# Will this change to a Trainium2 kernel pass its check?

The kernel runs 4 model parts in a row (eva02, gmlpl, whispd, pythia410) on the 8 cores of one Trainium2 chip. It is written with Tile and Bass and kept as a source tree under src/, which a build step joins into one file. The check builds it, runs it in the instruction-level simulator with the race detector on, and compares the outputs with a reference. The source before the change passes.

## The change

~~~diff
--- a/src/common/shared_stats.py
+++ b/src/common/shared_stats.py
@@ -6,9 +6,11 @@
     n = st.shape[1] * STATS
     ps = env.arena.bank(bank, 128, n)
     wait(nc.tensor, ready, free)
-    wait(nc.vector, s.pe(nc.tensor.transpose(ps, st[:].rearrange("p n s -> p (n s)"), k.ident32[:])))
+    turned = s.pe(nc.tensor.transpose(ps, st[:].rearrange("p n s -> p (n s)"), k.ident32[:]))
+    s.keep(turned, st, k.ident32)
+    wait(nc.vector, turned)
     t = s.dve(nc.vector.tensor_copy(rows[:], ps))
-    s.keep(t, rows, st)
+    s.keep(t, rows)
     return t
 def collect(env, s, k, everyone, mv, n, bank, eps, free=None):
     nc = env.nc
--- a/src/eva02/ffn.py
+++ b/src/eva02/ffn.py
@@ -25,6 +25,7 @@
         st = s.dve(nc.vector.bn_stats(out=w.hst[:, i, :], in_=w.hid[:, i, :]))
         if between and i in between:
             between[i](s)
+    s.keep(st, w.hid, w.hst)
     s.keep(t, w.ht, p.wgu, p.bgu, k.ones)
     return st, used
 def norm_hidden(env, s, p, k, w, mv_ready, banks, free=None):
--- a/src/whispd/cross_attention.py
+++ b/src/whispd/cross_attention.py
@@ -78,7 +78,7 @@
     t = s.pe(tr)
     wait(nc.vector, t)
     u = s.dve(nc.vector.tensor_copy(p.cmixt[:], ps))
-    s.keep(t, p.cmix)
+    s.keep(t, p.cmix, k.ident)
     s.keep(u, env.arena.pairs[bank // 2])
     return u
 
--- a/src/whispd/self_attention.py
+++ b/src/whispd/self_attention.py
@@ -17,7 +17,7 @@
     t = s.pe(mm)
     wait(nc.scalar, t)
     values = s.act(nc.scalar.copy(p.v[:], ps))
-    s.keep(t, p.ht, p.wqkv)
+    s.keep(t, p.ht, p.wqkv, p.bv, k.ones)
     return keys, queries, values
 def attend(env, s, p, k, keys, queries, values):
     nc, a = env.nc, env.arena
~~~

## Review

The change splits a keep call in shared_stats.py, adds one in ffn.py and lists more tiles in calls of cross_attention.py and self_attention.py. The first question is where keep is defined.

~~~text
$ grep -rnE 'def keep|def wait|class .*:|def (pe|dve|act|close|release)\b' src
src/gmlpl/plan.py:6:class Plan:
src/gmlpl/plan.py:29:class Wave:
src/common/norm.py:11:class NormBuffers:
src/common/section.py:3:class Line:
src/common/section.py:19:def wait(engine, *ticks):
src/common/section.py:26:class Section:
src/common/section.py:42:    def pe(self, inst):
src/common/section.py:44:    def act(self, inst):
src/common/section.py:46:    def dve(self, inst):
src/common/section.py:52:    def keep(self, ticks, *tensors):
src/common/arena.py:7:class Zone:
src/common/arena.py:22:class Arena:
src/common/stream.py:2:class Stream:
src/common/constants.py:5:class Constants:
src/common/columns.py:3:class Columns:
src/common/env.py:7:class Env:
src/common/exchange.py:6:class Meeting:
src/whispd/plan.py:5:class Plan:
src/whispd/cross_attention.py:52:    def dve(inst):
src/pythia410/plan.py:5:class Plan:
src/build.py:43:class Module:
src/eva02/front.py:27:class Tables:
src/eva02/front.py:97:class Rotation:
src/eva02/plan.py:5:class Plan:
src/eva02/plan.py:43:class Wave:
src/eva02/attention.py:10:class Pipeline:
~~~

The grep showed keep at line 52 of src/common/section.py, inside class Section. What does keep record, and what does a Section do with it when it ends?

~~~text
$ cat -n src/common/section.py | sed -n '1,80p'
1	from collections import namedtuple
2	Tick = namedtuple("Tick", "line n")
3	class Line:
4	    def __init__(self, tc, name, step=1):
5	        self.sem, self.step, self.n = tc.alloc_semaphore(name), step, 0
6	    def mark(self, inst):
7	        inst.then_inc(self.sem, self.step)
8	        self.n += self.step
9	        return Tick(self, self.n)
10	    @property
11	    def now(self):
12	        return Tick(self, self.n)
13	def flat(ticks):
14	    for t in ticks:
15	        if isinstance(t, (list, tuple)) and not isinstance(t, Tick):
16	            yield from flat(t)
17	        elif t is not None:
18	            yield t
19	def wait(engine, *ticks):
20	    top = {}
21	    for t in flat(ticks):
22	        if t.n > top.get(t.line, 0):
23	            top[t.line] = t.n
24	    for line, n in top.items():
25	        engine.wait_ge(line.sem, n)
26	class Section:
27	    def __init__(self, env, name):
28	        self.env, self.name, self.done = env, name, {}
29	        self.lines = env.lines
30	    def __enter__(self):
31	        for line in self.lines.values():
32	            line.n = 0
33	        self.guard = self.env.tc.tile_critical(name=self.name, done=self.done)
34	        self.guard.__enter__()
35	        return self
36	    def __exit__(self, *error):
37	        if error[0] is None:
38	            for line in self.lines.values():
39	                if line.n:
40	                    self.done.setdefault((line.sem, line.n), [])
41	        return self.guard.__exit__(*error)
42	    def pe(self, inst):
43	        return self.lines["pe"].mark(inst)
44	    def act(self, inst):
45	        return self.lines["act"].mark(inst)
46	    def dve(self, inst):
47	        return self.lines["dve"].mark(inst)
48	    def pool(self, inst):
49	        return self.lines["pool"].mark(inst)
50	    def now(self, name):
51	        return self.lines[name].now
52	    def keep(self, ticks, *tensors):
53	        for tick in flat([ticks]):
54	            if tick.n:
55	                self.done.setdefault((tick.line.sem, tick.n), []).extend(t[:] for t in tensors)
~~~

section.py lines 52 to 55 append tile views to the done dictionary under a semaphore and count, and line 33 passes it to tile_critical. What does the whole of src/common/shared_stats.py do with st, rows, ident32 and the tick returned?

~~~text
$ cat -n src/common/shared_stats.py | sed -n '1,70p'
1	from src.common.norm import STATS
2	from src.common.rsqrt import rsqrt
3	from src.common.section import wait
4	def turn_out(env, s, k, st, rows, bank, ready, free=None):
5	    nc = env.nc
6	    n = st.shape[1] * STATS
7	    ps = env.arena.bank(bank, 128, n)
8	    wait(nc.tensor, ready, free)
9	    wait(nc.vector, s.pe(nc.tensor.transpose(ps, st[:].rearrange("p n s -> p (n s)"), k.ident32[:])))
10	    t = s.dve(nc.vector.tensor_copy(rows[:], ps))
11	    s.keep(t, rows, st)
12	    return t
13	def collect(env, s, k, everyone, mv, n, bank, eps, free=None):
14	    nc = env.nc
15	    cols = n * STATS
16	    ps = env.arena.bank(bank, 8 * cols).rearrange("p (r s) -> p r s", r=8)
17	    wait(nc.tensor, free)
18	    for r in range(8):
19	        tr = nc.tensor.transpose(ps[:, r, :], everyone[:, r, :], k.ident32[:cols, :cols])
20	    t = s.pe(tr)
21	    s.keep(t, everyone, k.ident32)
22	    wait(nc.vector, t)
23	    for i in range(n):
24	        t = s.dve(nc.vector.bn_aggr(out=mv[:, i, :], in_=ps[:, :, i * STATS:(i + 1) * STATS]))
25	    done = rsqrt(env, s, mv[:, :, 1], eps, k.newton[:, 0, :n], k.newton[:, 1, :n], t)
26	    s.keep(done, k.newton)
27	    return t, done
~~~

turn_out keeps st and rows at the vector tick before the change. In src/eva02/ffn.py, which tick does st hold at the new keep, and which engines write w.hid and w.hst?

~~~text
$ cat -n src/eva02/ffn.py | sed -n '1,80p'
1	from concourse.mybir import AluOpType as Alu
2	from concourse.mybir import ActivationFunctionType as Act
3	from src.common.section import wait
4	from src.eva02 import config as c
5	def gate_up(env, s, p, k, w, ready, pairs, free=None, between=None):
6	    nc, a = env.nc, env.arena
7	    used = []
8	    for i in range(w.n):
9	        ps = a.pair(pairs[i % 2], c.FF)
10	        wait(nc.tensor, free if i < 2 else used[i - 2])
11	        for g in range(2):
12	            nc.tensor.matmul(ps[:, g, :], lhsT=k.ones[:], rhs=p.bgu[:, g, :], start=True, stop=False)
13	        for kt in range(c.KT):
14	            wait(nc.tensor, ready[kt] if i == 0 else None)
15	            for g in range(2):
16	                mm = nc.tensor.matmul(ps[:, g, :], lhsT=w.ht[:, kt, i * 128:(i + 1) * 128], rhs=p.wgu[:, kt, g, :], start=False, stop=kt == c.KT - 1)
17	        t = s.pe(mm)
18	        wait(nc.scalar, t)
19	        silu = s.act(nc.scalar.activation(out=p.silu[i % 2][:], in_=ps[:, 0, :], func=Act.Silu))
20	        wait(nc.vector, silu)
21	        hid = s.dve(nc.vector.tensor_tensor(out=w.hid[:, i, :], in0=ps[:, 1, :], in1=p.silu[i % 2][:], op=Alu.mult))
22	        used.append(hid)
23	        s.keep(hid, a.pairs[pairs[i % 2]], p.silu[i % 2])
24	        wait(nc.vector, hid)
25	        st = s.dve(nc.vector.bn_stats(out=w.hst[:, i, :], in_=w.hid[:, i, :]))
26	        if between and i in between:
27	            between[i](s)
28	    s.keep(t, w.ht, p.wgu, p.bgu, k.ones)
29	    return st, used
30	def norm_hidden(env, s, p, k, w, mv_ready, banks, free=None):
31	    nc, a = env.nc, env.arena
32	    wait(nc.vector, mv_ready)
33	    for i in range(w.n):
34	        t = s.dve(nc.vector.tensor_scalar(out=w.hid[:, i, :], in0=w.hid[:, i, :], scalar1=w.mv[:, i, 0:1], scalar2=w.mv[:, i, 1:2], op0=Alu.subtract, op1=Alu.mult))
35	    s.keep(t, w.mv)
36	    wait(nc.tensor, t, free)
37	    ready = []
38	    for j in range(c.FFK):
39	        ps = a.bank16(banks[j], w.n * 128, c.FFW)
40	        for i in range(w.n):
41	            tr = nc.tensor.transpose(ps[:, i * 128:(i + 1) * 128], w.hid[:, i, j * c.FFW:(j + 1) * c.FFW], k.ident[:])
42	        t = s.pe(tr)
43	        if j == 1:
44	            wait(nc.scalar, t)
45	            ready.append(s.act(nc.scalar.activation(out=w.hidt[:, j, :], in_=ps, func=Act.Identity, scale=p.cols("g_hid", j), bias=p.cols("b_hid", j))))
46	        else:
47	            wait(nc.vector, t)
48	            ready.append(s.dve(nc.vector.tensor_scalar(out=w.hidt[:, j, :], in0=ps, scalar1=p.cols("g_hid", j), scalar2=p.cols("b_hid", j), op0=Alu.mult, op1=Alu.add)))
49	    s.keep(t, w.hid)
50	    s.keep(ready, w.hidt, *[a.pairs[i] for i in sorted({b // 2 for b in banks})])
51	    return ready
52	def down_partial(env, s, p, w, ready, pairs, free=None):
53	    nc, a = env.nc, env.arena
54	    used = []
55	    for i in range(w.n):
56	        ps = a.pair(pairs[i % 2])
57	        wait(nc.tensor, free if i < 2 else used[i - 2], ready if i == 0 else None)
58	        for h in range(2):
59	            for j in range(c.FFK):
60	                mm = nc.tensor.matmul(ps[:, h, :], lhsT=w.hidt[:, j, i * 128:(i + 1) * 128], rhs=p.wdown[:, j, h * 512:(h + 1) * 512], start=j == 0, stop=j == c.FFK - 1)
61	        t = s.pe(mm)
62	        wait(nc.vector, t)
63	        x = s.dve(nc.vector.tensor_copy(w.part[:, i, 0:512], ps[:, 0, :]))
64	        wait(nc.scalar, t)
65	        y = s.act(nc.scalar.copy(w.part[:, i, 512:1024], ps[:, 1, :]))
66	        used.append([x, y])
67	        s.keep([x, y], a.pairs[pairs[i % 2]])
68	    s.keep(used[-1], w.part)
69	    s.keep(t, w.hidt, p.wdown)
70	    return used
~~~

ffn.py line 25 makes st a vector tick from bn_stats into w.hst. The keep call adds tile views under a key of done, so what a release means lies in the library and its pages. Which lines of the docs describe tile_critical and its done argument?

~~~text
$ grep -rnE 'tile_critical|\bdone\b' docs
(library or docs, not printed)
~~~

The docs grep pointed to docs/trainium-docs/programming-models/02-tile.md lines 118 to 160. What does a list under a done key promise, and what happens for a tile left out?

~~~text
$ cat -n docs/trainium-docs/programming-models/02-tile.md | sed -n '116,176p'
(library or docs, not printed)
~~~

02-tile.md, read from line 116, says a section given done keeps its drains, with a warning, if a tensor the context writes is left out, and that listed values must be true. The four hunks list such tensors, so drains may vanish: reads or overwrites after these sections then rest on listed ticks. The self_attention.py hunk adds p.bv and k.ones to the keep at the matrix tick t. Which instructions read p.bv and k.ones in that function, and at which tick do the last reads end?

~~~text
$ cat -n src/whispd/self_attention.py | sed -n '1,70p'
1	from concourse import bass
2	from concourse.mybir import AluOpType as Alu
3	from concourse.mybir import ActivationFunctionType as Act
4	from src.common.env import AX
5	from src.common.section import wait
6	from src.whispd import config as c
7	from src.whispd.block import heads_t
8	def project(env, s, p, k, ready, free=None):
9	    nc, a = env.nc, env.arena
10	    keys = heads_t(env, s, p, p.kt, p.wqkv[:, :, 0, :], p.ht, (0, 1), "b_k", ready=ready, free=free)
11	    mine = bass.ds(env.rank_on(nc.vector) // 4 * c.HALF, c.HALF)
12	    queries = heads_t(env, s, p, p.q, p.wqkv[:, :, 1, :], p.ht, (2, 3), "b_q", 0.125, cols=mine)
13	    ps = a.bank(6, c.COLS, c.T)
14	    nc.tensor.matmul(ps, lhsT=k.ones[:, :c.T], rhs=p.bv[:, 0, :], start=True, stop=False)
15	    for kt in range(c.KT):
16	        mm = nc.tensor.matmul(ps, lhsT=p.ht[:, kt, :], rhs=p.wqkv[:, kt, 2, :], start=False, stop=kt == c.KT - 1)
17	    t = s.pe(mm)
18	    wait(nc.scalar, t)
19	    values = s.act(nc.scalar.copy(p.v[:], ps))
20	    s.keep(t, p.ht, p.wqkv)
21	    return keys, queries, values
22	def attend(env, s, p, k, keys, queries, values):
23	    nc, a = env.nc, env.arena
24	    banks = [a.bank(h, c.T, c.HALF) for h in range(c.HEADS)]
25	    scored = []
26	    for h in range(c.HEADS):
27	        g, r = c.head_rows(h)
28	        wait(nc.tensor, keys, queries)
29	        nc.tensor.matmul(banks[h], lhsT=k.half[:], rhs=p.mask[:], start=True, stop=False)
30	        scored.append(s.pe(nc.tensor.matmul(banks[h], lhsT=p.q[g][r:r + 64, :c.HALF], rhs=p.kt[g][r:r + 64, :], start=False, stop=True)))
31	    neg, tot = p.neg[:c.HALF, :], p.sum[:c.HALF, :]
32	    wait(nc.vector, scored[1])
33	    t01 = s.dve(nc.vector.tensor_reduce(out=neg[:, 0:2], in_=a.pair(0, c.T, c.HALF), axis=AX.X, op=Alu.max, negate=True))
34	    wait(nc.vector, scored[2])
35	    t2 = s.dve(nc.vector.tensor_reduce(out=neg[:, 2:3], in_=banks[2], axis=AX.X, op=Alu.max, negate=True))
36	    for h in range(c.HEADS):
37	        wait(nc.scalar, t2 if h == 2 else t01)
38	        e = s.act(nc.scalar.activation(out=p.p[:, h, :], in_=banks[h], func=Act.Exp, bias=neg[:, h:h + 1], accum_out=tot[:, h:h + 1]))
39	    pt = a.bank16(4, c.HEADS * c.HALF, c.T).rearrange("p (h t) -> p h t", h=c.HEADS)
40	    wait(nc.tensor, e)
41	    for h in range(c.HEADS):
42	        tr = nc.tensor.transpose(pt[:, h, :], p.p[:, h, :], k.ident[:c.HALF, :c.HALF])
43	    t = s.pe(tr)
44	    wait(nc.vector, t)
45	    copied = s.dve(nc.vector.tensor_copy(p.pt[:], pt))
46	    r = s.dve(nc.vector.reciprocal(tot, tot))
47	    wait(nc.tensor, copied, values)
48	    out = a.bank(7, c.COLS, c.HALF).rearrange("p (h e) -> p h e", h=c.HEADS)
49	    for h in range(c.HEADS):
50	        mm = nc.tensor.matmul(out[:, h, :], lhsT=p.pt[:, h, :], rhs=p.v[:, h * 64:(h + 1) * 64], start=True, stop=True)
51	    t = s.pe(mm)
52	    wait(nc.vector, t, r)
53	    done = s.dve(nc.vector.tensor_tensor(out=p.mix[:].rearrange("p (h e) -> p h e", h=c.HEADS), in0=out, in1=tot.unsqueeze(2).to_broadcast([c.HALF, c.HEADS, 64]), op=Alu.mult))
54	    s.keep(t, k.half, p.mask, *p.q, *p.kt, p.v, p.p, p.pt, k.ident)
55	    s.keep(done, p.mix, p.neg, p.sum, *a.pairs)
56	    return done
57	def turn_mix(env, s, p, k, bank, free=None):
58	    nc = env.nc
59	    ps = env.arena.bank16(bank, c.KT * c.T).rearrange("p (k h t) -> p k h t", k=c.KT, h=2)
60	    rows = p.mg[:].rearrange("p (h j) f -> p h (j f)", h=2)
61	    wait(nc.tensor, free)
62	    for half in range(2):
63	        for kt in range(c.KT):
64	            tr = nc.tensor.transpose(ps[:, kt, half, :], rows[:, half, kt * 128:(kt + 1) * 128], k.ident[:c.HALF, :c.HALF])
65	    t = s.pe(tr)
66	    wait(nc.vector, t)
67	    u = s.dve(nc.vector.tensor_copy(p.mixt[:].rearrange("p k (h t) -> p k h t", h=2), ps))
68	    s.keep(t, p.mg, k.ident)
69	    s.keep(u, env.arena.pairs[bank // 2])
70	    return u
~~~

Whether each section is complete without drains needs every keep and its section. Which lines in src/ open sections or call the changed functions and their callbacks?

~~~text
$ grep -rnE 'Section\(env|between|self_attention\.|cross_attention\.|steps\.[a-z_]+\(|no_gpsimd|strict_bb|keepalive|clobber' src
src/gmlpl/steps.py:8:    with Section(env, "gmlp_ahead") as s:
src/gmlpl/steps.py:14:    with Section(env, f"gmlp_enter_{wave}") as s:
src/gmlpl/steps.py:19:    with Section(env, f"gmlp_in_{wave}") as s:
src/gmlpl/steps.py:29:    with Section(env, f"gmlp_mix_{wave}") as s:
src/gmlpl/steps.py:44:    with Section(env, f"gmlp_out_{wave}") as s:
src/schedule.py:66:        eva.gate(env, k, e, "b", between={1: finish_a})
src/whispd/steps.py:11:    with Section(env, "whisp_source_k") as s:
src/whispd/steps.py:21:    with Section(env, "whisp_source_v") as s:
src/whispd/steps.py:24:    with Section(env, "whisp_enter") as s:
src/whispd/steps.py:27:    with Section(env, "whisp_self") as s:
src/whispd/steps.py:32:        got = self_attention.project(env, s, p, k, ready)
src/whispd/steps.py:33:        self_attention.attend(env, s, p, k, *got)
src/whispd/steps.py:36:    with Section(env, "whisp_cross") as s:
src/whispd/steps.py:37:        u = self_attention.turn_mix(env, s, p, k, 7)
src/whispd/steps.py:46:        cross_attention.attend(env, s, p, k, [qs, low])
src/whispd/steps.py:49:    with Section(env, "whisp_join") as s:
src/whispd/steps.py:50:        t = cross_attention.join(env, s, p)
src/whispd/steps.py:51:        u = cross_attention.turn_mix(env, s, p, k, 4, t)
src/whispd/steps.py:60:    with Section(env, "whisp_ffn") as s:
src/whispd/steps.py:68:    with Section(env, "whisp_out") as s:
src/pythia410/steps.py:5:    with Section(env, f"pythia_keys_{chunks[0]}") as s:
src/pythia410/steps.py:8:    with Section(env, "pythia_in") as s:
src/pythia410/steps.py:20:    with Section(env, "pythia_out") as s:
src/eva02/steps.py:11:    with Section(env, "eva_front") as s:
src/eva02/steps.py:45:    with Section(env, f"eva_attend_{wave}") as s:
src/eva02/steps.py:54:    with Section(env, f"eva_own_{wave}") as s:
src/eva02/steps.py:56:def gate(env, k, p, wave, idle=0, between=None):
src/eva02/steps.py:58:    with Section(env, f"eva_gate_{wave}") as s:
src/eva02/steps.py:62:        st, used = ffn.gate_up(env, s, p, k, w, ready, (0, 1), between=between)
src/eva02/steps.py:67:    with Section(env, f"eva_down_{wave}") as s:
src/eva02/steps.py:76:    with Section(env, f"eva_out_{wave}") as s:
src/eva02/ffn.py:5:def gate_up(env, s, p, k, w, ready, pairs, free=None, between=None):
src/eva02/ffn.py:26:        if between and i in between:
src/eva02/ffn.py:27:            between[i](s)
~~~

whisp_self and whisp_join (lines 27 and 49 of whispd/steps.py) hold the two whispd hunks. What else do those sections read, write and keep, so that the drains depend on the new keeps alone?

~~~text
$ cat -n src/whispd/steps.py | sed -n '1,80p'
1	from src.common.norm import row_norm
2	from src.common.own import sum_rows
3	from src.common.section import Section, wait
4	from src.whispd import config as c
5	from src.whispd import cross_attention, enter, ffn, self_attention, source
6	from src.whispd.block import back, heads_t, norm_sum, turn
7	TO_OWNERS = "R (S a) n -> S (R a) n"
8	TO_ALL = "R a n -> S (R a) n"
9	def source_keys(env, k, p):
10	    pairs = env.arena.pairs
11	    with Section(env, "whisp_source_k") as s:
12	        t = p.cols.turn(env, k.ident, s)
13	        s.keep(t, pairs[3], p.cols.cols)
14	        done = source.turn_memory(env, s, p, k, (4, 5))
15	        ks = source.keys(env, s, p, (0, 1), [done, t], done)
16	        s.keep(done[-2:], pairs[2])
17	        s.keep(done, p.memt)
18	        s.keep(ks, p.cols.cols)
19	        s.keep(s.now("pe"), p.wckv)
20	def source_values(env, k, p):
21	    with Section(env, "whisp_source_v") as s:
22	        source.values(env, s, p, k, (4, 5))
23	def enter_rows(env, k, p, bias, pair):
24	    with Section(env, "whisp_enter") as s:
25	        enter.own_rows(env, s, p, k, bias, pair)
26	def self_attend(env, k, p):
27	    with Section(env, "whisp_self") as s:
28	        t = row_norm(env, s, [p.ln[0]], [(p.xb[:], p.xn[:], None)], c.EPS)
29	        s.keep(t, p.xb)
30	        ready = turn(env, s, p, k, p.xn, p.ht, (4, 6), "g_a", "b_a", t)
31	        s.keep(ready, p.xn)
32	        got = self_attention.project(env, s, p, k, ready)
33	        self_attention.attend(env, s, p, k, *got)
34	def cross_attend(env, k, p):
35	    a = env.arena
36	    with Section(env, "whisp_cross") as s:
37	        u = self_attention.turn_mix(env, s, p, k, 7)
38	        ps = a.pair(0, 384, c.T)
39	        ticks = back(env, s, k, ps, c.T, p.mixt, p.wo, p.brow[0], [(k.ident[:c.T, :c.T], p.xb)], u)
40	        s.keep(ticks[-1], p.mixt, p.wo, p.brow[0], p.xb, k.ones)
41	        t, low = norm_sum(env, s, p.ln[1], ps, ticks, p.hi, p.lo, p.xn)
42	        ready = turn(env, s, p, k, p.xn, p.ht, (4, 6), "g_c", "b_c", t)
43	        s.keep(ready, p.xn)
44	        qs = heads_t(env, s, p, p.q, p.wcq, p.ht, (2, 3), "b_cq", 0.125, ready=ready)
45	        s.keep(s.now("pe"), p.wcq, p.ht)
46	        cross_attention.attend(env, s, p, k, [qs, low])
47	def join(env, k, p):
48	    a = env.arena
49	    with Section(env, "whisp_join") as s:
50	        t = cross_attention.join(env, s, p)
51	        u = cross_attention.turn_mix(env, s, p, k, 4, t)
52	        ps = a.pair(0, 384, c.OWN)
53	        mine = k.own[c.OWN][:]
54	        ticks = back(env, s, k, ps, c.OWN, p.cmixt, p.wco, p.brow[1], [(mine, p.hi), (mine, p.lo)], u)
55	        s.keep(ticks[-1], p.cmixt, p.wco, p.brow[1], p.hi, p.lo, k.own[c.OWN], k.ones)
56	        t, low = norm_sum(env, s, p.ln[2], ps, ticks, p.oh, p.ol, p.xn2)
57	        s.keep(t, p.xn2)
58	        s.keep(low, a.pairs[0])
59	def feed_forward(env, k, p):
60	    with Section(env, "whisp_ffn") as s:
61	        ready = turn(env, s, p, k, p.xn, p.ht, (4, 6), "g_m", "b_m", None)
62	        s.keep(s.now("pe"), p.xn)
63	        hid = ffn.up(env, s, p, (0, 1, 2), ready)
64	        ffn.down_partial(env, s, p, 3, hid, ready)
65	        s.keep(hid, env.arena.pairs[0], env.arena.pairs[1])
66	def finish(env, k, p):
67	    nc, a = env.nc, env.arena
68	    with Section(env, "whisp_out") as s:
69	        ps = a.pair(0, 384, c.OWN)
70	        eye = k.ident[:c.OWN, :c.OWN]
71	        ticks = sum_rows(env, s, k, ps, p.land, c.OWN, 1, c.OWN, bias=p.brow[2][:], residual=[(eye, p.oh), (eye, p.ol)])
72	        s.keep(ticks[-1], p.land, p.oh, p.ol, p.brow[2], k.picks[c.OWN][0], k.ident, k.ones)
73	        wait(nc.vector, ticks[0])
74	        x = s.dve(nc.vector.tensor_copy(p.y2own[:, 0:384], ps[:, 0, :]))
75	        wait(nc.scalar, ticks[1])
76	        y = s.act(nc.scalar.copy(p.y2own[:, 384:768], ps[:, 1, :]))
77	        s.keep([x, y], p.y2own, a.pairs[0])
78	def store(env, p):
79	    env.nc.sync.dma_start(out=env.outs[2][:, :], in_=p.y[:])
~~~

whisp_self and whisp_join call turn, heads_t, back and norm_sum of src/whispd/block.py, and whisp_join keeps pair 0 at the tick low alone. Which engines read pair 0 there, and does low follow all of those reads?

~~~text
$ cat -n src/whispd/block.py | sed -n '1,80p'
1	from concourse.mybir import AluOpType as Alu
2	from concourse.mybir import ActivationFunctionType as Act
3	from src.common.norm import row_apply, row_stats
4	from src.common.section import wait
5	from src.whispd import config as c
6	def halves(t):
7	    return t.rearrange("p (h n) -> p h n", h=2)
8	def turn(env, s, p, k, src, dst, banks, gain, bias, ready, free=None):
9	    nc, rows = env.nc, src.shape[0]
10	    wait(nc.tensor, ready, free)
11	    out = []
12	    for kts, bank, on_act in ((tuple(kt for kt in range(c.KT) if kt not in c.ON_ACT), banks[0], False), (c.ON_ACT, banks[1], True)):
13	        ps = env.arena.bank16(bank, len(kts) * rows).rearrange("p (k r) -> p k r", r=rows)
14	        for i, kt in enumerate(kts):
15	            tr = nc.tensor.transpose(ps[:, i, :], src[:, kt * 128:(kt + 1) * 128], k.ident[:rows, :rows])
16	        t = s.pe(tr)
17	        wait(nc.scalar if on_act else nc.vector, t)
18	        for i, kt in enumerate(kts):
19	            if on_act:
20	                u = s.act(nc.scalar.activation(out=dst[:, kt, :], in_=ps[:, i, :], func=Act.Identity, scale=p.cols(gain, kt), bias=p.cols(bias, kt)))
21	            else:
22	                u = s.dve(nc.vector.tensor_scalar(out=dst[:, kt, :], in0=ps[:, i, :], scalar1=p.cols(gain, kt), scalar2=p.cols(bias, kt), op0=Alu.mult, op1=Alu.add))
23	            out.append(u)
24	        s.keep(u, env.arena.pairs[bank // 2], p.cols.cols)
25	    s.keep(t, k.ident)
26	    return out
27	def norm_sum(env, s, buf, ps, ticks, hi, lo, xn):
28	    nc = env.nc
29	    t = row_stats(env, s, buf, [(ps[:, h, :], ticks[h]) for h in range(2)], c.EPS)
30	    wait(nc.scalar, buf.read)
31	    high = s.act(nc.scalar.copy(halves(hi[:]), ps))
32	    done = row_apply(env, s, buf, halves(xn[:]), ps, [t, high])
33	    low = s.dve(nc.vector.tensor_tensor(out=halves(lo[:]), in0=ps, in1=halves(hi[:]), op=Alu.subtract))
34	    s.keep(low, hi, lo)
35	    return done, low
36	def heads_t(env, s, p, dst, w, ht, banks, name, scale=1.0, cols=None, ready=None, free=None):
37	    nc, n = env.nc, ht.shape[2]
38	    out = []
39	    wait(nc.tensor, free, ready)
40	    for g, (x, m) in enumerate(c.GROUPS):
41	        ps = env.arena.bank(banks[g], n, m)
42	        for kt in range(c.KT):
43	            mm = nc.tensor.matmul(ps, lhsT=w[:, kt, x:x + m], rhs=ht[:, kt, :], start=kt == 0, stop=kt == c.KT - 1)
44	        wait(nc.vector, s.pe(mm))
45	        src = ps if cols is None else ps[:, cols]
46	        t = s.dve(nc.vector.tensor_scalar(out=dst[g][:, :src.shape[-1]], in0=src, scalar1=p.cols(f"{name}{g}"), scalar2=scale, op0=Alu.add, op1=Alu.mult))
47	        s.keep(t, env.arena.pairs[banks[g] // 2])
48	        out.append(t)
49	    return out
50	def back(env, s, k, ps, rows, at, w, row, residuals, ready, free=None):
51	    nc = env.nc
52	    wait(nc.tensor, free)
53	    ticks = []
54	    for h in range(2):
55	        cols = slice(h * 384, (h + 1) * 384)
56	        nc.tensor.matmul(ps[:, h, :], lhsT=k.ones[:, :rows], rhs=row[:, cols], start=True, stop=False)
57	        for lhs, rhs in residuals:
58	            nc.tensor.matmul(ps[:, h, :], lhsT=lhs, rhs=rhs[:, cols], start=False, stop=False)
59	    wait(nc.tensor, ready)
60	    for h in range(2):
61	        cols = slice(h * 384, (h + 1) * 384)
62	        for kt in range(c.KT):
63	            mm = nc.tensor.matmul(ps[:, h, :], lhsT=at[:, kt, :], rhs=w[:, kt, cols], start=False, stop=kt == c.KT - 1)
64	        ticks.append(s.pe(mm))
65	    return ticks
~~~

block.py lines 24, 46 and 47 show one untrue listing in whisp_self: heads_t reads p.cols later than the ticks in turn that list p.cols.cols. norm_sum orders high before low. Where does the whispd plan place cols, and can a later plan share those bytes?

~~~text
$ cat -n src/whispd/plan.py | sed -n '1,80p'
1	from src.common.arena import BF16, F32
2	from src.common.columns import Columns
3	from src.common.norm import NormBuffers
4	from src.whispd import config as c
5	class Plan:
6	    def __init__(self, env, k):
7	        a, s = env.arena, env.src
8	        t = a["side"].take
9	        self.wckv = t("w_wckv", [128, c.KT, 2, c.COLS])
10	        self.wqkv = t("w_wqkv", [128, c.KT, 3, c.COLS])
11	        self.wcq = t("w_wcq", [128, c.KT, c.COLS])
12	        self.wup = t("w_wup", [128, c.KT, c.FF])
13	        self.wdown = t("w_wdown", [128, c.FK, c.D])
14	        self.ckt = [t(f"w_ckt{g}", [n, c.SRC]) for g, (_, n) in enumerate(c.GROUPS)]
15	        self.cv = t("w_cv", [128, c.ST, c.COLS])
16	        self.bv = t("w_bv", [1, 2, c.COLS])
17	        self.brow = [t(f"w_brow{i}", [1, c.D]) for i in range(3)]
18	        self.mask = t("w_mask", [c.T, c.T])
19	        self.pay = t("w_pay", [c.T, c.PAY], F32)
20	        self.hi = t("w_hi", [c.T, c.D])
21	        self.lo = t("w_lo", [c.T, c.D])
22	        at = a["side"].at
23	        self.mem = t("w_mem", [128, c.ST, c.D])
24	        self.memt = t("w_memt", [128, c.KT, c.SRC])
25	        end = a["side"].at
26	        a["side"].rewind(at)
27	        self.wo = t("w_wo", [128, c.KT, c.D])
28	        self.wco = t("w_wco", [128, c.KT, c.D])
29	        assert a["side"].at == end
30	        self.hid = t("w_hid", [128, c.FK, c.T])
31	        self.land = t("w_land", [c.T, 1, c.D])
32	        vec = [(n, s("whispd_" + n), 128) for n in ("g_a", "b_a", "g_c", "b_c", "g_m", "b_m", "b_up")]
33	        for n in ("b_q", "b_k", "b_cq", "b_ck"):
34	            vec += [(f"{n}{g}", env.ins["whispd_" + n][x:x + m], m) for g, (x, m) in enumerate(c.GROUPS)]
35	        self.cols = Columns(env, a["side"], "w", 7, vec)
36	        self.tokens(env, k)
37	    def tokens(self, env, k):
38	        zone = env.arena["main"]
39	        zone.rewind()
40	        t = zone.take
41	        self.mix = t("w_mix", [c.HALF, c.COLS])
42	        zone.rewind()
43	        self.pays = t("w_pays", [c.OWN, 8, c.PAY], F32)
44	        zone.rewind()
45	        self.x0 = t("w_x0", [c.OWN, c.D])
46	        self.y1 = t("w_y1", [c.OWN, c.D])
47	        self.xn2 = t("w_xn2", [c.OWN, c.D])
48	        self.xb = t("w_xb", [c.T, c.D])
49	        self.xn = t("w_xn", [c.T, c.D])
50	        self.ln = [NormBuffers(zone, f"w_ln{i}", n, c.D, k.power) for i, n in enumerate((c.T, c.T, c.OWN))]
51	        self.ht = t("w_ht", [128, c.KT, c.T])
52	        self.q = [t(f"w_q{g}", [n, c.T]) for g, (_, n) in enumerate(c.GROUPS)]
53	        self.kt = [t(f"w_kt{g}", [n, c.T]) for g, (_, n) in enumerate(c.GROUPS)]
54	        self.v = t("w_v", [c.T, c.COLS])
55	        self.neg = t("w_neg", [c.T, c.HEADS], F32)
56	        self.sum = t("w_sum", [c.T, c.HEADS], F32)
57	        self.p = t("w_p", [c.HALF, c.HEADS, c.T])
58	        self.pt = t("w_pt", [c.T, c.HEADS, c.HALF])
59	        self.mixt = t("w_mixt", [128, c.KT, c.T])
60	        self.cmixt = t("w_cmixt", [128, c.KT, c.OWN])
61	        self.oh = t("w_oh", [c.OWN, c.D])
62	        self.ol = t("w_ol", [c.OWN, c.D])
63	        self.fm = t("w_fm", [c.OWN, 4, 24], F32)
64	        at = zone.at
65	        self.mg = t("w_mg", [c.HALF, 8, c.COLS])
66	        zone.rewind(at)
67	        self.cp = [t(f"w_cp{h}", [c.T, c.SRC]) for h in range(2)]
68	        zone.rewind(at)
69	        self.cmix = t("w_cmix", [c.OWN, 2, c.D])
70	        zone.rewind(at)
71	        self.y2own = t("w_y2own", [c.OWN, c.D])
72	        self.pd = t("w_pd", [c.T, c.D])
73	        zone.at = max(at + 3072, zone.at)
74	        at = zone.at
75	        self.cpt = [t(f"w_cpt{h}", [128, c.ST, c.T]) for h in range(2)]
76	        zone.rewind(at)
77	        self.y = t("w_y", [c.T, c.D])
~~~

The whispd cols lie in side, at plan.py line 35. In which zones does the pythia plan place its tiles?

~~~text
$ cat -n src/pythia410/plan.py | sed -n '1,60p'
1	from src.common.arena import BF16, F32
2	from src.common.columns import Columns
3	from src.common.norm import NormBuffers
4	from src.pythia410 import config as c
5	class Plan:
6	    def __init__(self, env, k):
7	        a, s = env.arena, env.src
8	        t = a["wave_b"].take
9	        self.kt = t("p_kt", [128, c.B, c.KEYS])
10	        self.kc = [t(f"p_kc{i}", [128, c.CHUNK, c.COLS]) for i in range(c.RING)]
11	        self.qd = a["wave_a"].take("p_qd", [128, c.B, 2 * c.B])
12	        a["front"].rewind()
13	        t = a["front"].take
14	        self.vc = t("p_vc", [128, c.B, c.COLS])
15	        self.wqkv = t("p_wqkv", [128, c.KT, 3, c.COLS])
16	        self.wo = t("p_wo", [128, c.D])
17	        self.wup = t("p_wup", [128, c.KT, c.FF])
18	        self.wdown = t("p_wdown", [128, c.FK, c.D])
19	        self.bqkv = t("p_bqkv", [1, 3, c.COLS])
20	        self.cs = t("p_cs", [c.B, 2, c.ROT])
21	        self.tab = t("p_tab", [c.B, 2, 4, c.ROT])
22	        self.hid = t("p_hid", [128, c.FK, c.B])
23	        self.ha = t("p_ha", [128, c.KT, c.B])
24	        self.hm = t("p_hm", [128, c.KT, c.B])
25	        self.ln = NormBuffers(a["front"], "p_ln", c.B, c.D, k.power)
26	        vec = [(n, s("pythia410_" + n), 128) for n in ("g_a", "b_a", "g_m", "b_m", "b_up")]
27	        self.cols = Columns(env, a["front"], "p", 7, vec)
28	        a["wave_a"].rewind()
29	        t = a["wave_a"].take
30	        self.brow = [t(f"p_brow{i}", [1, c.D]) for i in range(2)]
31	        self.x = t("p_x", [c.B, c.D])
32	        self.xn = t("p_xn", [c.B, c.D])
33	        self.rt = t("p_rt", [c.B, 4, 4, c.ROT], F32)
34	        self.qkv = t("p_qkv", [c.B, 3, c.COLS])
35	        self.vt = t("p_vt", [128, c.B])
36	        self.neg = t("p_neg", [2 * c.B, 1], F32)
37	        self.sum = t("p_sum", [2 * c.B, 1], F32)
38	        self.p = t("p_p", [2 * c.B, c.KEYS])
39	        self.pt = t("p_pt", [128, 2 * c.B])
40	        self.pn = t("p_pn", [1, 2 * c.B])
41	        self.new = t("p_new", [128, c.B], F32)
42	        self.mixt = t("p_mixt", [128, c.B])
43	        self.part = t("p_part", [c.B, c.D])
44	        self.land = t("p_land", [c.B, 1, c.D])
45	        self.yown = t("p_yown", [c.OWN, c.D])
46	        self.y = t("p_y", [c.B, c.D])
~~~

The pythia plan takes wave_a, wave_b and front, not side, where whispd cols lie at plan.py line 35. Is the result of the check a pass?

## Verdict

1. No instruction changes and no hunk adds or drops a wait in a section body; only done lists do. w.hid, w.hst, k.ident32, k.ident, p.bv and k.ones gain ticks; st moves from the vector copy to the PE transpose.
2. 02-tile.md says that where done lacks a tensor written in the context, the section keeps its drains and a warning is given. So eva_gate, whisp_self and whisp_join likely drained before; now they likely rest on ticks.
3. st: the transpose (shared_stats.py line 9) waits for ready and reads st last. True.
4. w.hid: bn_stats at ffn.py line 25 is its last use in gate_up; gate_up's st is from the last i. True.
5. p.bv and k.ones: read at self_attention.py line 14, ahead of t on PE. True.
6. PSUM: gate_up lists its pairs at hid; whisp_join's pair 0 is listed at low, which follows high and row_apply. True.
7. Weightiest: whisp_self lists p.cols.cols in turn (block.py line 24), yet heads_t reads it later at line 46. No later writer was seen: cols lies in side (plan.py line 35), and pythia's plan takes wave_a, wave_b and front. It likely does not fire.
8. Deadlock: the change adds no wait to the bodies, and listed counts are reached in them. Open: rsqrt's body and gmlpl's plan were not read; weighed as low risk.

Forecast: passes.

## The check

~~~text
tile_stack_eva02_gmlpl_whispd_pythia410.py: 49 modules, 2271 lines
Relative error of output 0 in the simulator: 5.332e-03
Relative error of output 1 in the simulator: 6.443e-03
Relative error of output 2 in the simulator: 7.934e-03
Relative error of output 3 in the simulator: 8.402e-03
1 passed
~~~

## What the pass rests on

The check answered that the changed kernel passes with all four outputs in tolerance. Its split of turn_out leaves st under the PE tick and rows under the vector tick t, and schedule.py line 53 gathers ea.st_rows after eva_gate_a. Does the gather still read finished bytes if rows is listed at turned, one step earlier?

In turn_out of src/common/shared_stats.py the change splits one listing into two. The tick t of the vector tensor_copy is what tells Tile that rows holds the turned statistics. Without it, rows is listed at the PE transpose, which ends before the copy starts. The gather of ea.st_rows at schedule.py line 53 would then wait for the transpose and not for the copy, so the send reads st_rows while the copy is unordered with it. The race detector should report a write by DVE against the read of the send.

~~~diff
--- a/src/common/shared_stats.py
+++ b/src/common/shared_stats.py
@@ -10,7 +10,7 @@
     s.keep(turned, st, k.ident32)
     wait(nc.vector, turned)
     t = s.dve(nc.vector.tensor_copy(rows[:], ps))
-    s.keep(t, rows)
+    s.keep(turned, rows)
     return t
 def collect(env, s, k, everyone, mv, n, bank, eps, free=None):
     nc = env.nc
~~~

The kernel builds, then the run stops on a data race between the DVE copy into e_str_a and the send that gathers it; an uninitialized read of e_str_a is the likely alternative.

~~~text
tile_stack_eva02_gmlpl_whispd_pythia410.py: 49 modules, 2271 lines
E   concourse.bass_interp.WorkerRaceCondition: Worker process crashed during simulation: 1 (exit code 1), 6 (exit code 1), 7 (exit code 1)
E   Worker 1 raised bass_rust.RaceCondition: Single-core race (core 0)
E   READ(timed_kernel/e_str_a_187) without proper synchronization with prior op WRITE(timed_kernel/e_str_a_187) which is DVE instruction #111, but this READ is only synchronized with DVE instructions through #110.
E   Prior Instruction I-1360 : DVE TensorCopy wait:S[line_pe]>=84 out=[dt.float32@timed_kernel/e_str_a_187_set:[[128, 12], [1, 128]]] in=[dt.float32@pair3_set:[[1024, 12], [1, 128]]]  update:S[line_dve]++1 layer=timed_kernel
E   Current Instruction I-1373 :  PL RemoteDMABroadcastHostgenTriggerAnt wait:S[monotonic_255]>=R[Pool_monotonic_255_cnt] out=[dt.float32@timed_kernel/e_sta_a_188_set:[[1024, 12], [1, 1024]]] in=[dt.float32@timed_kernel/e_str_a_187_set:[[128, 12], [1, 128]]] contiguous_bytes=512 remote_sem=120 remote_sem_name=collective_3_88 local_sem_update=SyncUpdate(sync_type='semaphore', id=130, ant_name='DMAHOSTGEN3_88', update_mode='sem-add-imm', update_value=16, update_reg=None) src_stride_d=0 src_stride_i=262144 src_stride_j=0 dst_stride_s=512 dst_stride_i=262144 dst_stride_j=0 dim_i=12 dim_j=1 dst_shared=False cce=0 cce_dtype=0 replica_group_size=8 port_peer_only=False  layer=timed_kernel
E   Prior WRITE AP: PhysicalAccessPattern(ap=[[128, 12], [1, 128]], offset=0, dtype=dt.float32, dynamic_ap_info=None, memref='timed_kernel/e_str_a_187', memsetref='timed_kernel/e_str_a_187_set', shape_register=None, bass_ap=None)
E   Current READ AP: PhysicalAccessPattern(ap=[[128, 12], [1, 128]], offset=0, dtype=dt.float32, dynamic_ap_info=None, memref='timed_kernel/e_str_a_187', memsetref='timed_kernel/e_str_a_187_set', shape_register=None, bass_ap=None)
E   Shadow view of prior WRITE:648
E   Shadow view of current READ:648
E   Prior Instruction Traceback:
E     File "test_sim_stack_eva02_gmlpl_whispd_pythia410.py", line 1161, in test_tile_stack_eva02_gmlpl_whispd_pythia410
E       _rtest()
E     File "test_sim_stack_eva02_gmlpl_whispd_pythia410.py", line 867, in test_tile_stack_eva02_gmlpl_whispd_pythia410
E       _ret = tile_stack_eva02_gmlpl_whispd_pythia410_kernel(tc, ins, outs)
E     File "src/main.py:9, in tile_stack_eva02_gmlpl_whispd_pythia410_kernel
E       schedule__run(tc, ins, outs)
E     File "src/schedule.py:148, in schedule__run
E       schedule__program(env, k, stream, e, g, w, q)
E     File "src/schedule.py:52, in schedule__program
E       eva02_steps__gate(env, k, e, "a")
E     File "src/eva02/steps.py:63, in eva02_steps__gate
E       t = common_shared_stats__turn_out(env, s, k, w.hst, w.st_rows, 6, st, ready)
E     File "src/common/shared_stats.py:12, in common_shared_stats__turn_out
E       t = s.dve(nc.vector.tensor_copy(rows[:], ps))
E   Current Instruction Traceback:
E     File "test_sim_stack_eva02_gmlpl_whispd_pythia410.py", line 1161, in test_tile_stack_eva02_gmlpl_whispd_pythia410
E       _rtest()
E     File "test_sim_stack_eva02_gmlpl_whispd_pythia410.py", line 867, in test_tile_stack_eva02_gmlpl_whispd_pythia410
E       _ret = tile_stack_eva02_gmlpl_whispd_pythia410_kernel(tc, ins, outs)
E     File "src/main.py:9, in tile_stack_eva02_gmlpl_whispd_pythia410_kernel
E       schedule__run(tc, ins, outs)
E     File "src/schedule.py:148, in schedule__run
E       schedule__program(env, k, stream, e, g, w, q)
E     File "src/schedule.py:53, in schedule__program
E       m.gather(ea.st_rows[:], common_exchange__STATS)
E     File "src/common/exchange.py:14, in gather
E       self.send(src, repeat=pattern, sizes=sizes or None)
E     File "src/common/exchange.py:11, in send
E       inc = self.cc.remote_dma_broadcast_einops(dst, src, remote_sem=sem, **word)
E     File "concourse/tile.py", line 989, in remote_dma_broadcast_einops
...
E     File "concourse/bass.py", line 830, in remote_dma_broadcast_einops
E   caused by RuntimeError: in instruction I-1373: OpDebugInfo(OpDebugInfoData { op_name: None, tensorizer_id: None, filename: Some("tile_stack_eva02_gmlpl_whispd_pythia410.py"), lineno: Some(253), bass_funcname: Some("common_exchange__Meeting.send"), kernel_name: Some("test_tile_stack_eva02_gmlpl_whispd_pythia410:timed_kernel"), 
E   (The other workers' errors are in this exception's `raised`, and on stderr.)
1 failed
~~~

## Why

In src/common/shared_stats.py the changed turn_out lists st and k.ident32 under the PE tick of the transpose, and rows still under t, the DVE tick of the tensor_copy that writes it. No hunk adds or drops a wait in a section body. With rows listed at turned instead of t, the run failed with RaceCondition on core 0: the gather at src/schedule.py line 53 read e_str_a while synchronized with DVE only through #110, and the copy was #111. That run isolates the tick of rows; the move of st, the other new listings and any drain they remove were not isolated. In these runs rows listed under the copy's tick, as before the change, passed, and rows listed under the earlier transpose raced with the gather.

Read before the verdict: src/common/section.py:1-80, src/common/shared_stats.py:1-70, src/eva02/ffn.py:1-80, docs/trainium-docs/programming-models/02-tile.md:116-176, src/whispd/self_attention.py:1-70, src/whispd/steps.py:1-80, src/whispd/block.py:1-80, src/whispd/plan.py:1-80, src/pythia410/plan.py:1-60.
